# Will this change to a Trainium2 kernel pass its check?

The kernel runs 3 model parts in a row (amd135, samvit, qwen05) on the 8 cores of one Trainium2 chip. It is written with Tile and Bass and kept as a source tree under src/, which a build step joins into one file. The check builds it, runs it in the instruction-level simulator with the race detector on, and compares the outputs with a reference. The source before the change passes.

## The change

~~~diff
--- a/src/amd135/feed.py
+++ b/src/amd135/feed.py
@@ -13,14 +13,18 @@
         k.nc.tensor.wait_ge(s.summed, i + 1)
         norm.flip_blocks(k, sb.xn, i, FLIP[i])
     norm.keep_warm(k, 3, 6)
+    def wide(n, i):
+        name, signal = (("gate", s.gate_done), ("up", s.up_done))[i]
+        c = slice(512 * n, 512 * n + 512)
+        mlp.expand(k, n, lambda b: w[f"{name}{b // 2}"][:, b % 2, c], EXPAND[n % 2][i], signal, n == 0 and i == 0)
     def both(n):
-        for i, (name, signal) in enumerate((("gate", s.gate_done), ("up", s.up_done))):
-            c = slice(512 * n, 512 * n + 512)
-            mlp.expand(k, n, lambda b: w[f"{name}{b // 2}"][:, b % 2, c], EXPAND[n % 2][i], signal, n == 0 and i == 0)
+        wide(n, 0)
+        wide(n, 1)
     def down(n):
         mlp.contract(k, n, w[f"down{n}"], n == PIECES - 1)
-    both(0)
-    both(1)
+    for i in range(2):
+        wide(0, i)
+        wide(1, i)
     mlp.flip_hid(k, 0)
     both(2)
     down(0)
--- a/src/schedule.py
+++ b/src/schedule.py
@@ -87,25 +87,26 @@
         prologue(k, now(a0, "k"), now(a0, "q v"))
         k.odd = nc.sync.partition_id() % 2
         stream.small(k, "masks", s.masks, consts.half_masks(k))
-        stream.start(k, "stream", now(a0, "o"))
+        stream.start(k, "stream", now(a0, "o gate0"))
         transformer(
             k, (lambda: amd_heads.run(k, 0, a0), lambda: amd_attend.run(k, 0), lambda: amd_feed.run(k, 0, a0, False)),
-            ([], behind(s.scored, 1, now(a0, "gate0 gate1 gate2 up0 up1")),
-             behind(s.joined, 2, now(a0, "up2 down0 down1 down2 down3")), now(a1, "k q v o gate0 gate1 gate2")),
+            ([], behind(s.scored, 1, now(a0, "gate1 gate2 up0 up1")),
+             behind(s.joined, 2, now(a0, "up2 down0 down1 down2 down3")), now(a1, "k q v o gate0")),
             after=lambda: later_tables(k),
         )
         transformer(
             k, (lambda: amd_heads.run(k, 1, a1), lambda: amd_attend.run(k, 1), lambda: amd_feed.run(k, 1, a1, True)),
-            ([], behind(s.scored, 13, now(a1, "up0 up1 up2 down0")),
-             behind(s.joined, 4, now(a1, "down1 down2 down3")), now(w, "k q v o up0 up1 up2")),
+            ([], behind(s.scored, 13, now(a1, "gate1 gate2 up0 up1")),
+             behind(s.joined, 4, now(a1, "up2 down0 down1 down2 down3")), now(w, "k q v")),
             waiting=lambda: later_columns(k),
         )
         stream.small(k, "cache", s.cached, qwen_loads.cache_keys(k))
+        stream.start(k, "stream", now(w, "o up0"))
         transformer(
-            k, (lambda: sam_heads.run(k, w), lambda: sam_attend.run(k), None), ([], behind(s.scored, 25, now(w, "up3 up4 up5 down0"))),
-            shared=[k.sb.gather], waiting=lambda: qwen_cache.run(k), beside=lambda cc: exchange.gather_rows(k, cc, exchange.SLOTS, k.sb.xb[:]), between=lambda: store(k, outs[0]),
+            k, (lambda: sam_heads.run(k, w), lambda: sam_attend.run(k), None), ([], behind(s.scored, 25, now(w, "up1 up2 up3"))),
+            shared=[k.sb.gather], waiting=lambda: qwen_cache.run(k), beside=lambda cc: exchange.gather_rows(k, cc, exchange.SLOTS, k.sb.xb[:]),
         )
-        decode(k, w, behind(s.joined, 6, now(w, "down1 down2 down3 down4 down5")))
+        decode(k, w, behind(s.joined, 6, now(w, "down0 up4 down1 up5 down2 down3 down4 down5")))
 def decode(k, sam, loads):
     nc, q = k.nc, open_plan(k)
     w = qwen_loads.pieces(k)
@@ -113,6 +114,7 @@
         for t in (q.q_blocks, q.tile_max):
             nc.gpsimd.memset(t[:], 0.0)
         stream.start(k, "stream", loads)
+        store(k, k.outs[0])
         sam_feed.run(k, sam)
         stream.start(k, "stream", [(w[n], None, 0) for n in ("qkv", "past_v")])
         for n in ("gate", "up"):
~~~

## Review

The diff moves store(k, outs[0]) out of the between argument of the sam transformer in src/schedule.py and into decode as store(k, k.outs[0]), and it reorders the weight streams. This look opens src/schedule.py: what do store and transformer do, and what does the between argument run beside?

~~~text
$ cat -n src/schedule.py | sed -n '1,80p'
1	from types import SimpleNamespace
2	from concourse import mybir
3	from src.common import attention, consts, exchange, stream
4	from src.common.arena import open_arena
5	from src.common.signals import open_signals
6	from src.amd135 import attend as amd_attend
7	from src.amd135 import config as amd_config
8	from src.amd135 import feed as amd_feed
9	from src.amd135 import heads as amd_heads
10	from src.amd135 import loads as amd_loads
11	from src.samvit import attend as sam_attend
12	from src.samvit import config as sam_config
13	from src.samvit import feed as sam_feed
14	from src.samvit import heads as sam_heads
15	from src.samvit import loads as sam_loads
16	from src.qwen05 import attend as qwen_attend
17	from src.qwen05 import cache as qwen_cache
18	from src.qwen05 import feed as qwen_feed
19	from src.qwen05 import last as qwen_last
20	from src.qwen05 import loads as qwen_loads
21	from src.qwen05 import project as qwen_project
22	from src.qwen05.plan import open_plan
23	IN_ORDER = {mybir.EngineType.PE, mybir.EngineType.DVE, mybir.EngineType.SP, mybir.EngineType.Pool}
24	def gains_late(ins):
25	    sam = [(ins[f"samvit_{n}"][:], at) for n, at in (("g_a", sam_config.GAIN_A), ("b_a", sam_config.BIAS_A), ("g_m", sam_config.GAIN_M), ("b_m", sam_config.BIAS_M))]
26	    return [(src, at - 24) for src, at in sam + qwen_loads.vectors(ins)]
27	def prologue(k, first, rest):
28	    nc, sb, ins = k.nc, k.sb, k.ins
29	    nc.sync.dma_start(out=sb.xb[:], in_=ins["amd135_x"][:, :])
30	    consts.load_tables(k)
31	    for _, out, src in consts.gain_rows(sb.gains_raw, [(ins["amd135_g_a"][:, :], 0), (ins["amd135_g_m"][:, :], 12)]):
32	        nc.sync.dma_start(out=out, in_=src)
33	    stream.start(k, "stream", first)
34	    nc.sync.dma_start(out=sb.cos[:, 0, :], in_=ins["amd135_cos"][:, :])
35	    nc.sync.dma_start(out=sb.sin[:, 1, :], in_=ins["amd135_sin"][:, :])
36	    stream.start(k, "stream", rest)
37	    attention.prepare(k)
38	    nc.vector.memset(sb.ones_f[:], 1.0)
39	    nc.vector.memset(sb.gains_late[:], 0.0)
40	    nc.vector.tensor_copy(sb.x[:], sb.xb[:])
41	    consts.gains_to_columns(k, sb.gains_raw, 24, 0, 5)
42	    nc.scalar.copy(sb.cos[:, 1, :], sb.cos[:, 0, :])
43	    nc.scalar.mul(sb.sin[:, 0, :], sb.sin[:, 1, :], -1.0)
44	def later_tables(k):
45	    sb = k.sb
46	    late = consts.gain_rows(sb.gains_late, gains_late(k.ins)) + qwen_loads.turn_rows(k, sb.gains_late)
47	    stream.small(k, "late", k.s.late, late + sam_loads.bias_rows(k) + sam_loads.position_biases(k))
48	def later_columns(k):
49	    consts.gains_to_columns(k, k.sb.gains_late, 50, 24, 5)
50	    qwen_loads.turn_matrix(k)
51	    sam_loads.scale_positions(k)
52	def store(k, out):
53	    k.nc.sync.dma_start(out=out[:, :].rearrange("(r p) f -> p r f", r=8), in_=k.sb.gather[:])
54	def transformer(k, stages, loads, shared=(), beside=None, waiting=None, after=None, between=None):
55	    heads, attend, feed = stages
56	    with exchange.open_attention(k, shared) as cc:
57	        stream.start(k, "stream", loads[0])
58	        heads()
59	        exchange.send_heads(k, cc)
60	        if beside:
61	            beside(cc)
62	        if waiting:
63	            waiting()
64	        stream.start(k, "stream", loads[1])
65	        if after:
66	            after()
67	        attend()
68	        exchange.send_full_mix(k, cc)
69	        exchange.send_half_mix(k, cc)
70	    if between:
71	        between()
72	    if feed:
73	        stream.start(k, "stream", loads[2])
74	        feed()
75	        stream.start(k, "stream", loads[3])
76	def run(tc, ins, outs):
77	    nc = tc.nc
78	    arena = open_arena(nc)
79	    k = SimpleNamespace(tc=tc, nc=nc, ins=ins, outs=outs, arena=arena, sb=arena.sb, banks=arena.banks, whole=arena.whole, s=open_signals(tc))
80	    a0, a1, w = amd_loads.pieces(k, 0), amd_loads.pieces(k, 1), sam_loads.pieces(k)
~~~

These lines showed that store is a sync DMA reading sb.gather at line 53, and that between ran just after the open_attention block at lines 70-71; behind was not shown there. This look reads on in src/schedule.py through the second hunk: what do decode and behind put between the end of attention and the moved store?

~~~text
$ cat -n src/schedule.py | sed -n '80,150p'
80	    a0, a1, w = amd_loads.pieces(k, 0), amd_loads.pieces(k, 1), sam_loads.pieces(k)
81	    s = k.s
82	    def now(w, names):
83	        return [(w[n], None, 0) for n in names.split()]
84	    def behind(signal, count, loads):
85	        return [(loads[0][0], signal, count)] + loads[1:]
86	    with tc.manual_schedule(engines=IN_ORDER):
87	        prologue(k, now(a0, "k"), now(a0, "q v"))
88	        k.odd = nc.sync.partition_id() % 2
89	        stream.small(k, "masks", s.masks, consts.half_masks(k))
90	        stream.start(k, "stream", now(a0, "o"))
91	        transformer(
92	            k, (lambda: amd_heads.run(k, 0, a0), lambda: amd_attend.run(k, 0), lambda: amd_feed.run(k, 0, a0, False)),
93	            ([], behind(s.scored, 1, now(a0, "gate0 gate1 gate2 up0 up1")),
94	             behind(s.joined, 2, now(a0, "up2 down0 down1 down2 down3")), now(a1, "k q v o gate0 gate1 gate2")),
95	            after=lambda: later_tables(k),
96	        )
97	        transformer(
98	            k, (lambda: amd_heads.run(k, 1, a1), lambda: amd_attend.run(k, 1), lambda: amd_feed.run(k, 1, a1, True)),
99	            ([], behind(s.scored, 13, now(a1, "up0 up1 up2 down0")),
100	             behind(s.joined, 4, now(a1, "down1 down2 down3")), now(w, "k q v o up0 up1 up2")),
101	            waiting=lambda: later_columns(k),
102	        )
103	        stream.small(k, "cache", s.cached, qwen_loads.cache_keys(k))
104	        transformer(
105	            k, (lambda: sam_heads.run(k, w), lambda: sam_attend.run(k), None), ([], behind(s.scored, 25, now(w, "up3 up4 up5 down0"))),
106	            shared=[k.sb.gather], waiting=lambda: qwen_cache.run(k), beside=lambda cc: exchange.gather_rows(k, cc, exchange.SLOTS, k.sb.xb[:]), between=lambda: store(k, outs[0]),
107	        )
108	        decode(k, w, behind(s.joined, 6, now(w, "down1 down2 down3 down4 down5")))
109	def decode(k, sam, loads):
110	    nc, q = k.nc, open_plan(k)
111	    w = qwen_loads.pieces(k)
112	    with exchange.open_exchange(k, [q.rows_in, q.messages, q.parts, k.sb.gather], 4) as cc:
113	        for t in (q.q_blocks, q.tile_max):
114	            nc.gpsimd.memset(t[:], 0.0)
115	        stream.start(k, "stream", loads)
116	        sam_feed.run(k, sam)
117	        stream.start(k, "stream", [(w[n], None, 0) for n in ("qkv", "past_v")])
118	        for n in ("gate", "up"):
119	            nc.vector.memset(w[n][:, :, 608:640], 0.0)
120	        stream.start(k, "stream", [(w[n], None, 0) for n in ("o", "gate", "up", "down")])
121	        exchange.send(cc, 0, q.rows_in[:], k.sb.xb[1:32:2, :], "R (S b) f -> S b R f", q.rows_in[:])
122	        qwen_project.run(k, q, w)
123	        exchange.gather_rows(k, cc, 3, k.sb.xb[:])
124	        qwen_attend.run(k, q, w)
125	        exchange.send(cc, 1, q.messages[:].rearrange("p r a n -> p r (a n)"), q.message[:].rearrange("p a n -> p (a n)"), "R p f -> S p R f", q.messages[:], repeat=True)
126	        qwen_feed.run(k, q, w)
127	        exchange.send(cc, 2, q.parts[:], q.part[:], "R p f -> S p R f", q.parts[:], repeat=True)
128	        stream.pause(k, "pause", k.s.q_dve, 30)
129	        store(k, k.outs[1])
130	        qwen_last.run(k, q)
131	    nc.sync.dma_start(out=k.outs[2][:, :], in_=q.y[:])
~~~

These lines showed that behind hangs the wait on the first piece, that decode opens an exchange over k.sb.gather, and that the moved store would sit after memsets and a stream gated on s.joined 6, before gather_rows at line 123. From open_exchange and gather_rows: what does src/common/exchange.py shield gather with, and what writes it?

~~~text
$ cat -n src/common/exchange.py | sed -n '1,80p'
1	from src.common.kinds import CORES
2	GROUP = [list(range(CORES))]
3	SLOTS = 4
4	def open_exchange(k, shared, sems):
5	    return k.tc.collective(replica_groups=GROUP, shared_outs=[t[:] for t in shared], sems=sems)
6	def open_attention(k, more=()):
7	    sb = k.sb
8	    return open_exchange(k, [sb.kq, sb.vals, sb.mixF, sb.mixH, *more], SLOTS + len(more))
9	def send(cc, slot, out, src, pattern, acquire, repeat=False):
10	    how = {"repeat": pattern} if repeat else {"rearrange": pattern}
11	    inc = cc.remote_dma_broadcast_einops(out, src, remote_sem=cc.sems[slot], **how)
12	    cc.wait_inc(cc.sems[slot], inc, acquire=[acquire])
13	def send_heads(k, cc):
14	    sb = k.sb
15	    send(cc, 0, sb.kq[0:64], sb.send_kq[:], "R p S f -> S p R f", sb.kq[:])
16	    send(cc, 1, sb.vals[:], sb.send_v[:], "R p S f -> S p R f", sb.vals[:])
17	def send_full_mix(k, cc):
18	    send(cc, 2, k.sb.mixF[:], k.sb.mix_full[:], "R p S f -> S p R f", k.sb.mixF[:])
19	def send_half_mix(k, cc):
20	    send(cc, 3, k.sb.mixH[:], k.sb.mix_half[:], "R p S f -> S p R f", k.sb.mixH[:])
21	def gather_rows(k, cc, slot, src):
22	    send(cc, slot, k.sb.gather[:], src, "R p f -> S p R f", k.sb.gather[:], repeat=True)
~~~

Lines 4-5, 9-12 and 21-22 showed that the list handed to open_exchange becomes shared_outs, that gather_rows sends into gather, and that send names it in the acquire of wait_inc, but not which engine writes it. Hazard one is remote writes into gather while the store still reads; hazard two is a refusal of a read before acquire. Where does lib/concourse define collective, shared_outs and acquire?

~~~text
$ grep -rnE 'shared_outs|def collective|def wait_inc|def remote_dma_broadcast_einops' lib/concourse
(library or docs, not printed)
~~~

The grep pointed to lib/concourse/tile.py, with the shared_outs class field at line 692, wait_inc at 727 and the broadcast at 952. This look reads lines 676-755 of the class: does the collective's entry release shared outputs to the peers, and what becomes of a local read placed inside before any acquire?

~~~text
$ cat -n lib/concourse/tile.py | sed -n '676,755p'
(library or docs, not printed)
~~~

From the diff, over the whole of src/: which lines use gather, the tile that store reads at src/schedule.py line 53, and where is its memory placed?

~~~text
$ grep -rnE 'gather\b|gather_rows' src
src/schedule.py:53:    k.nc.sync.dma_start(out=out[:, :].rearrange("(r p) f -> p r f", r=8), in_=k.sb.gather[:])
src/schedule.py:106:            shared=[k.sb.gather], waiting=lambda: qwen_cache.run(k), beside=lambda cc: exchange.gather_rows(k, cc, exchange.SLOTS, k.sb.xb[:]), between=lambda: store(k, outs[0]),
src/schedule.py:112:    with exchange.open_exchange(k, [q.rows_in, q.messages, q.parts, k.sb.gather], 4) as cc:
src/schedule.py:123:        exchange.gather_rows(k, cc, 3, k.sb.xb[:])
src/common/arena.py:46:    "gather": ([128, 8, 768], BF),
src/common/exchange.py:21:def gather_rows(k, cc, slot, src):
src/common/exchange.py:22:    send(cc, slot, k.sb.gather[:], src, "R p f -> S p R f", k.sb.gather[:], repeat=True)
~~~

The class text showed an entry barrier with a wait on it that goes with the transfers, and acquire, among other effects, holding the core's subsequent accesses to the named buffers until the arrivals. The src/ grep showed every use of gather: store at line 53 reads it and gather_rows writes it, so hazard one concerns the second gather_rows. This look opens the broadcast at line 952 of lib/concourse/tile.py: does a send wait for, or refuse, local reads made inside the collective?

~~~text
$ cat -n lib/concourse/tile.py | sed -n '952,1030p'
(library or docs, not printed)
~~~

Lines 968-1009 of lib/concourse/tile.py take the trigger's entry-barrier wait from a helper (line 994) and held no explicit refusal of, or wait for, local reads; whether exact dependencies add a wait they did not show. For hazard one the question is what the entry signal waits for. Where do the docs say how the barrier treats reads of shared outputs made before or after entry?

~~~text
$ grep -rnE 'entry barrier|shared_outs|barrier'"'"'s signal' docs
(library or docs, not printed)
~~~

The docs grep pointed to docs/trainium-docs/programming-models/02-tile.md line 87, on listing a tile in the signal that allows other cores' writes into it; it did not show how a read after entry is treated. In lib/concourse/tile.py, where is the entry signal built, and is the release of shared_outs fixed at entry?

~~~text
$ grep -rnE 'release=|synchronizes=|entry barrier.*(read|access|wait)|(earlier|later|last) (reads|accesses)' lib/concourse/tile.py
(library or docs, not printed)
~~~

The grep pointed to lib/concourse/tile.py lines 2487 and 2500, where the shared buffers are handed to release at two alternative places; it did not show which instruction carries them. This look reads around them for hazard one: is that release a signal issued at entry, so that a store placed in the body stands behind it?

~~~text
$ cat -n lib/concourse/tile.py | sed -n '2446,2512p'
(library or docs, not printed)
~~~

Lines 2480-2488 of lib/concourse/tile.py showed the first entry signal, made when the collective opens, carrying the shared buffers as its release except on HBM pairs, so the moved store stands behind that release in program order. The diff sets the store behind stream.start in decode. From src/common/stream.py: on which queue do loads stand, and could loads or their waits order the store's completion before a later send, or block the queue?

~~~text
$ cat -n src/common/stream.py | sed -n '1,60p'
1	from src.common.arena import ring_piece
2	class Piece:
3	    def __init__(self, k, name, place, offset, shape, loads):
4	        self.tensor = ring_piece(k.nc, k.arena, name, offset, shape)
5	        self.place = place
6	        self.loads = [(cut(self.tensor), src) for cut, src in loads]
7	    def __getitem__(self, index):
8	        return self.tensor[index]
9	def rows_of(src):
10	    return src.rearrange("(b p) n -> p b n", p=128)
11	def whole(t):
12	    return t[:]
13	def head_rows(src):
14	    heads = src.rearrange("(j t e) n -> e j t n", j=4, t=3)
15	    return [
16	        (lambda t: t[0:64, 0:4, :], heads[:, :, 0, :]), (lambda t: t[64:128, 0:4, :], heads[:, :, 2, :]),
17	        (lambda t: t[0:64, 4:6, :], heads[:, 0:4:2, 1, :]), (lambda t: t[64:128, 4:6, :], heads[:, 1:4:2, 1, :]),
18	    ]
19	def start(k, name, loads):
20	    nc, done = k.nc, {}
21	    if not loads:
22	        return
23	    with k.tc.tile_critical(name=name, done=done):
24	        for piece, signal, count in loads:
25	            if signal is not None:
26	                nc.sync.wait_ge(signal, count)
27	            sem = k.s.ring[piece.place]
28	            for out, src in piece.loads:
29	                nc.sync.dma_start(out=out, in_=src).then_inc(sem, 16)
30	            done[(sem, 16 * len(piece.loads))] = [piece[:]]
31	def small(k, name, signal, loads):
32	    nc = k.nc
33	    tensors = {id(t): t for t, _, _ in loads}
34	    with nc.allow_non_contiguous_dma(reason="small rows"), k.tc.tile_critical(name=name, done={(signal, 16 * len(loads)): [t[:] for t in tensors.values()]}):
35	        for _, out, src in loads:
36	            nc.sync.dma_start(out=out, in_=src).then_inc(signal, 16)
37	def pause(k, name, signal, count):
38	    with k.tc.tile_critical(name=name, done={}):
39	        k.nc.sync.wait_ge(signal, count)
~~~

Lines 24-30 of stream.py showed loads on sync in list order, raising s.ring[piece.place], with nothing there tying a later send to the store. Hazards three, ring bytes or counts disturbed by the new order, and four, a wait blocking sync, stay open. Where does src/ set piece places and offsets, wait on ring counts, and raise joined or scored?

~~~text
$ grep -rnE 'Piece\(|ring_piece|ring\b|RING|PLACES?\b|s\.joined|s\.scored|OFFSET' src
src/qwen05/plan.py:2:from src.common.arena import RING, size_of
src/qwen05/plan.py:47:    for plan, at, end in ((EARLY, k.arena.start["send_kq"], k.arena.start["mix_full"]), (LATE, LATE_START, RING)):
src/qwen05/loads.py:13:    w["past_v"] = Piece(k, "qwen_past_v", 0, 8192, cache, cache_loads(ins["qwen05_v_past"]))
src/qwen05/loads.py:15:    w["qkv"] = Piece(k, "qwen_qkv", 1, 16384, [128, BLOCKS, 1152], qkv)
src/qwen05/loads.py:17:    w["o"] = Piece(k, "qwen_o", 2, 36864, [128, BLOCKS, WIDTH], [(lambda t, g=g: t[64 * g : 64 * g + 64], heads[g]) for g in range(2)])
src/qwen05/loads.py:19:        w[name] = Piece(k, f"qwen_{name}", place, at, [128, BLOCKS, 640], [(lambda t: t[:, :, 0:FF], rows_of(ins[f"qwen05_w_{name}"][:, :]))])
src/qwen05/loads.py:21:    w["down"] = Piece(k, "qwen_down", 5, 67328, [128, FF_BLOCKS, WIDTH], [
src/samvit/feed.py:44:    outproj.add_residual(k, sb.x, (0, 1), s.joined, 1, s.widened)
src/samvit/feed.py:62:        (s.joined, 2): [sb.mixT[:], w["o"][:]],
src/samvit/loads.py:8:        w[n] = Piece(k, f"sam_{n}", i, 9216 * i, [128, 6, 768], [(whole, rows_of(ins[f"samvit_w_{n}"][:, :]))])
src/samvit/loads.py:9:    w["o"] = Piece(k, "sam_o", 3, 27648, [128, 6, 768], head_rows(ins["samvit_w_o"][:, :]))
src/samvit/loads.py:12:        w[f"up{n}"] = Piece(k, f"sam_up{n}", 4 + n, 36864 + 6144 * n, [128, 6, 512], [(whole, rows_of(ins["samvit_w_up"][:, c]))])
src/samvit/loads.py:13:        w[f"down{n}"] = Piece(k, f"sam_down{n}", 10 + n, 73728 + 6144 * n, [128, 4, 768], [(whole, rows_of(ins["samvit_w_down"][c, :]))])
src/schedule.py:93:            ([], behind(s.scored, 1, now(a0, "gate0 gate1 gate2 up0 up1")),
src/schedule.py:94:             behind(s.joined, 2, now(a0, "up2 down0 down1 down2 down3")), now(a1, "k q v o gate0 gate1 gate2")),
src/schedule.py:99:            ([], behind(s.scored, 13, now(a1, "up0 up1 up2 down0")),
src/schedule.py:100:             behind(s.joined, 4, now(a1, "down1 down2 down3")), now(w, "k q v o up0 up1 up2")),
src/schedule.py:105:            k, (lambda: sam_heads.run(k, w), lambda: sam_attend.run(k), None), ([], behind(s.scored, 25, now(w, "up3 up4 up5 down0"))),
src/schedule.py:108:        decode(k, w, behind(s.joined, 6, now(w, "down1 down2 down3 down4 down5")))
src/common/arena.py:3:RING = 110592
src/common/arena.py:60:    at = RING
src/common/arena.py:75:def ring_piece(nc, arena, name, offset, shape, kind=BF):
src/common/arena.py:76:    assert offset + size_of(shape, kind) <= RING, name
src/common/stream.py:1:from src.common.arena import ring_piece
src/common/stream.py:4:        self.tensor = ring_piece(k.nc, k.arena, name, offset, shape)
src/common/stream.py:27:            sem = k.s.ring[piece.place]
src/common/signals.py:9:RING = 16
src/common/signals.py:12:    s.ring = [tc.alloc_semaphore(f"ring{i}") for i in range(RING)]
src/common/outproj.py:35:            last.then_inc(s.joined, 1)
src/common/attention.py:26:    last.then_inc(s.scored, 1)
src/common/attention.py:29:    nc.vector.wait_ge(s.scored, i + 1)
src/common/attention.py:127:        (s.scored, 12): [],
src/amd135/feed.py:48:    outproj.add_residual(k, sb.xn, (0, 1), s.joined, 1, s.summed)
src/amd135/feed.py:51:    outproj.add_residual(k, sb.x, (0, 1), s.joined, 1, s.widened)
src/amd135/feed.py:64:        (s.joined, 2): [sb.mixT[:], w["o"][:]],
src/amd135/loads.py:8:        w[n] = Piece(k, f"amd{layer}_{n}", i, BLOCK * i, [128, 6, 768], [(whole, rows_of(ins[f"amd135_w_{n}"][layer, :, :]))])
src/amd135/loads.py:9:    w["o"] = Piece(k, f"amd{layer}_o", 3, BLOCK * 3, [128, 6, 768], head_rows(ins["amd135_w_o"][layer, :, :]))
src/amd135/loads.py:13:            w[f"{name}{i}"] = Piece(k, f"amd{layer}_{name}{i}", place + i, at + 8192 * i, [128, 2, 2048], [(whole, rows)])
src/amd135/loads.py:16:        w[f"down{n}"] = Piece(k, f"amd{layer}_down{n}", 10 + n, DOWN + 6144 * n, [128, 4, 768], [(whole, rows)])
src/build.py:6:module's names by string (globals(), getattr on a module), assignments to another module's names.
~~~

The grep gave places and offsets: the sam pieces up and down use places 4+n and 10+n at 36864+6144n and 73728+6144n, so the reordered sam list does not overlap itself; joined is raised at outproj.py line 35. Full ring counts, the amd offsets behind BLOCK and the expand order stay open. The question now is whether peers' second gather is unordered with the moved store.

## Verdict

1. The change moves the first store from line 71 of src/schedule.py, ahead of decode, into decode's collective (line 112), after its stream. It also reorders loads and the expand work.
2. The store reads gather by a sync DMA (line 53). The src/ grep showed gather_rows as the writer, called at lines 106 and 123. Acquisition at exchange.py line 12 orders the store after the first gather.
3. Before, the store preceded open_exchange, which lists gather in shared_outs. The first entry signal at tile.py lines 2482-2488 carries those buffers as its release, except on HBM pairs, so the sends of that exchange, which stand behind its entry barrier, followed the read.
4. Now the read follows that release. The send at tile.py lines 989-1004 carries the issue token and, where it is the collective's first operation in a basic block, the entry wait; the lines read show no later signal from this core's store to its peers. A peer can reach line 123 while this store reads gather. The slot 0 message at line 121 passes between cores, but nothing read makes it wait for the store. The bodies of sam_feed and qwen_project were not read, so an indirect order through them is open but unlikely.
5. Loads: stream.py lines 24-30 keep list order; the sam pieces have separate places and bytes (samvit/loads.py lines 12-13), so that list likely holds. The joined 6 wait existed before. AMD ring reuse, expand order and PSUM banks remain open, weighed as lesser.
6. The remote write against the unguarded store weighs most: likely a data race.

Forecast: data race.

## The check

~~~text
tile_stack_amd135_samvit_qwen05.py: 31 modules, 1502 lines
E   concourse.bass_interp.WorkerRaceCondition: Worker process crashed during simulation: 1 (exit code 1), 2 (exit code 1), 3 (exit code 1), 4 (exit code 1), 5 (exit code 1), 6 (exit code 1), 7 (exit code 1), 8 (exit code 1)
E   Worker 1 raised bass_rust.RaceCondition: Multi-core race on timed_kernel/gather_135: prior op issued by core 0, current op issued by core 1 (detected on core 0)
E   WRITE(timed_kernel/gather_135) without proper synchronization with prior op READ(timed_kernel/gather_135) that updates DMAHW6_88 to 16, but this WRITE only waited on DMAHW6_88 >= 0. The prior op is SDMA packets on HWDGE queue of SP (qSPDynamicHW) engines 0,1,2,3,4,5,6,7,8,9,10,11,12,13,14,15 (#93 on engine 0).
E   Prior Instruction I-2473 :  SP DMACopy wait:S[DMAHOSTGEN0_88]>=80 out=[dt.bfloat16@out_0_set:[[768, 128], [98304, 8], [1, 768]]] in=[dt.bfloat16@timed_kernel/gather_135_set:[[6144, 128], [768, 8], [1, 768]]] queue=qSPDynamicHW mode=Copy oob_is_err=True cce_op=AluOpType.bypass single_packet=False ant_dge_precooked=True  update:S[DMAHW6_88]+=16 layer=timed_kernel
E   Current Instruction I-2885 :  PL RemoteDMABroadcastHostgenTriggerAnt wait:S[DMAHW6_88]>=16 out=[dt.bfloat16@timed_kernel/gather_135_set:[[6144, 128], [1, 6144]]] in=[dt.bfloat16@timed_kernel/xb_95_set:[[768, 128], [1, 768]]] contiguous_bytes=1536 remote_sem=165 remote_sem_name=collective_0_88 local_sem_update=SyncUpdate(sync_type='semaphore', id=185, ant_name='DMAHOSTGEN2_88', update_mode='sem-add-imm', update_value=16, update_reg=None) src_stride_d=0 src_stride_i=262144 src_stride_j=0 dst_stride_s=1536 dst_stride_i=262144 dst_stride_j=0 dim_i=128 dim_j=1 dst_shared=False cce=0 cce_dtype=0 replica_group_size=8 port_peer_only=False  layer=timed_kernel
E   Prior READ AP: PhysicalAccessPattern(ap=[[6144, 128], [768, 8], [1, 768]], offset=0, dtype=dt.bfloat16, dynamic_ap_info=None, memref='timed_kernel/gather_135', memsetref='timed_kernel/gather_135_set', shape_register=None, bass_ap=None)
E   Current WRITE AP: PhysicalAccessPattern(ap=[[6144, 128], [1, 768]], offset=768, dtype=dt.bfloat16, dynamic_ap_info=None, memref='timed_kernel/gather_135', memsetref='timed_kernel/gather_135_set', shape_register=None, bass_ap=None)
E   Shadow view of prior READ:954
E   Shadow view of current WRITE:857
E   Prior Instruction Traceback:
E     File "test_sim_stack_amd135_samvit_qwen05.py", line 1161, in test_tile_stack_amd135_samvit_qwen05
E       _rtest()
E     File "test_sim_stack_amd135_samvit_qwen05.py", line 867, in test_tile_stack_amd135_samvit_qwen05
E       _ret = tile_stack_amd135_samvit_qwen05_kernel(tc, ins, outs)
E     File "src/main.py:16, in tile_stack_amd135_samvit_qwen05_kernel
E       schedule__run(tc, ins, outs)
E     File "src/schedule.py:109, in schedule__run
E       schedule__decode(k, w, behind(s.joined, 6, now(w, "down0 up4 down1 up5 down2 down3 down4 down5")))
E     File "src/schedule.py:117, in schedule__decode
E       schedule__store(k, k.outs[0])
E     File "src/schedule.py:53, in schedule__store
E       k.nc.sync.dma_start(out=out[:, :].rearrange("(r p) f -> p r f", r=8), in_=k.sb.gather[:])
E   Current Instruction Traceback:
E     File "test_sim_stack_amd135_samvit_qwen05.py", line 1161, in test_tile_stack_amd135_samvit_qwen05
E       _rtest()
E     File "test_sim_stack_amd135_samvit_qwen05.py", line 867, in test_tile_stack_amd135_samvit_qwen05
E       _ret = tile_stack_amd135_samvit_qwen05_kernel(tc, ins, outs)
E     File "src/main.py:16, in tile_stack_amd135_samvit_qwen05_kernel
E       schedule__run(tc, ins, outs)
E     File "src/schedule.py:109, in schedule__run
E       schedule__decode(k, w, behind(s.joined, 6, now(w, "down0 up4 down1 up5 down2 down3 down4 down5")))
E     File "src/schedule.py:125, in schedule__decode
E       common_exchange__gather_rows(k, cc, 3, k.sb.xb[:])
E     File "src/common/exchange.py:22, in common_exchange__gather_rows
E       common_exchange__send(cc, slot, k.sb.gather[:], src, "R p f -> S p R f", k.sb.gather[:], repeat=True)
E     File "src/common/exchange.py:11, in common_exchange__send
E       inc = cc.remote_dma_broadcast_einops(out, src, remote_sem=cc.sems[slot], **how)
E     File "concourse/tile.py", line 989, in remote_dma_broadcast_einops
E     File "concourse/bass.py", line 830, in remote_dma_broadcast_einops
E   (The other workers' errors are in this exception's `raised`, and on stderr.)
1 failed
~~~

## Finding the cause

The output confirmed a race on gather: the store at src/schedule.py line 117 on core 0 against core 1's gather_rows send at line 125. One possible cure puts the store ahead of the entry signal. From the s.joined wait that gates the loads ahead of the store: what does src/samvit/feed.py count joined to, and does Pool take part?

~~~text
$ cat -n src/samvit/feed.py | sed -n '1,75p'
1	from src.common import mlp, norm, outproj
2	from src.common.kinds import ACT, BF
3	from src.common.mlp import DOWN, EXPAND, FLIP
4	from src.samvit.config import BIAS_M, EPS, GAIN_M, PIECES, ROW_UP, ROWS
5	def pe(k, w):
6	    s, sb = k.s, k.sb
7	    outproj.flip_full(k)
8	    outproj.join(k, w["o"], (0, 1, 2, 3))
9	    norm.keep_warm(k, 8, 6)
10	    outproj.flip_half(k)
11	    outproj.join(k, w["o"], (4, 5), ROWS["o"])
12	    norm.keep_warm(k, 12, 6)
13	    for i in range(2):
14	        k.nc.tensor.wait_ge(s.centered, i + 1)
15	        norm.flip_blocks(k, sb.xn, i, FLIP[i])
16	    def up(n):
17	        mlp.expand(k, n, lambda b: w[f"up{n}"][:, b, :], EXPAND[n % 2][0], s.up_done, n == 0, ROW_UP[n])
18	    def down(n):
19	        mlp.contract(k, n, w[f"down{n}"], n == PIECES - 1, ROWS["down"])
20	    up(0)
21	    up(1)
22	    for n in range(3):
23	        mlp.flip_hid(k, n)
24	        up(n + 2)
25	        down(n)
26	    mlp.flip_hid(k, 3)
27	    up(5)
28	    mlp.flip_hid(k, 4)
29	    down(3)
30	    down(4)
31	    mlp.flip_hid(k, 5)
32	    down(5)
33	def act(k):
34	    nc, s, sb = k.nc, k.s, k.sb
35	    outproj.mix_operand(k, nc.scalar.copy, nc.scalar.wait_ge, 0)
36	    outproj.mix_operand(k, nc.scalar.copy, nc.scalar.wait_ge, 1)
37	    for n in range(PIECES):
38	        nc.scalar.wait_ge(s.up_done, n + 1)
39	        if n >= 2:
40	            nc.scalar.wait_ge(s.hid_flipped, n - 1)
41	        nc.scalar.activation(sb.hid[:, n % 2, :], k.banks[EXPAND[n % 2][0]], ACT.Gelu_apprx_tanh).then_inc(s.hid_done, 1)
42	def dve(k, st, gain, bias):
43	    nc, s, sb = k.nc, k.s, k.sb
44	    outproj.add_residual(k, sb.x, (0, 1), s.joined, 1, s.widened)
45	    nc.vector.wait_ge(s.widened, 2)
46	    norm.moments(k, sb.x, st)
47	    norm.center(k, sb.x, sb.xn, st)
48	    for i in range(2):
49	        norm.gain_bias_blocks(k, sb.hT2, gain, bias, i, FLIP[i])
50	    for n in range(PIECES):
51	        nc.vector.wait_ge(s.hid_flipped, n + 1)
52	        ps = k.banks[FLIP[n % 2]][:, 0:256].bitcast(BF)
53	        nc.vector.tensor_copy(sb.hidT[:, n % 3].rearrange("p b t -> p (b t)"), ps).then_inc(s.hid_ready, 1)
54	    outproj.add_residual(k, sb.xb, DOWN, s.down_done, 2 * PIECES - 1, s.next_in)
55	def run(k, w):
56	    s, sb, bank = k.s, k.sb, k.whole
57	    st = sb.stats_m
58	    gain, bias = (sb.gains[:, c : c + 6] for c in (GAIN_M, BIAS_M))
59	    done = {
60	        (s.mix_flipped, 2): [sb.mixF[:], sb.mixH[:]],
61	        (s.mix_ready, 2): [],
62	        (s.joined, 2): [sb.mixT[:], w["o"][:]],
63	        (s.widened, 2): [],
64	        (s.aggregated, 2): [], (s.squared, 1): [], (s.scaled, 1): [sb.minus_half[:]], (s.pool_step, 1): [],
65	        (s.centered, 2): [st[:]],
66	        (s.flipped, 2): [sb.xn[:]],
67	        (s.operand, 2): [sb.gains[:]],
68	        (s.up_done, PIECES): [w[f"up{n}"][:] for n in range(PIECES)] + [sb.hT2[:]],
69	        (s.hid_done, PIECES): [bank[0], bank[2]],
70	        (s.hid_flipped, PIECES): [sb.hid[:], sb.tables[:]],
71	        (s.hid_ready, PIECES): [bank[4], bank[5]],
72	        (s.down_done, 2 * PIECES): [w[f"down{n}"][:] for n in range(PIECES)] + [sb.hidT[:], sb.rows[:], sb.ones[:]],
73	        (s.next_in, 2): [sb.x[:], sb.xb[:], bank[6], bank[7]],
74	    }
75	    with k.tc.tile_critical(name="sam_feed", done=done):
~~~

Lines 62 and 64 of src/samvit/feed.py showed joined counted to 2 and pool_step to 1 in this feed; they did not show pool_step's engine. One candidate cure opens the decode exchange after sam_feed. The earlier grep named LATE_START and two plans at line 47 of src/qwen05/plan.py: do the shared tiles overlay bytes that sam_feed uses?

~~~text
$ cat -n src/qwen05/plan.py | sed -n '1,60p'
1	from types import SimpleNamespace
2	from src.common.arena import RING, size_of
3	from src.common.kinds import BF, F32
4	from src.qwen05.config import BLOCKS, FF_BLOCKS, OWN, QKV_BLOCKS, TILES, TOKENS, WIDTH
5	EARLY = {
6	    "rows_in": ([OWN, 8, 768], BF),
7	    "messages": ([128, 8, 3, BLOCKS * OWN], BF),
8	    "parts": ([128, 8, BLOCKS * TOKENS], F32),
9	    "probsT": ([128, OWN, TILES + 1, 14], BF),
10	    "shifted": ([128, OWN, TILES + 1, 14], F32),
11	    "q_blocks": ([128, OWN, 16], BF),
12	    "tile_max": ([128, OWN, 32], BF),
13	    "message": ([128, 3, BLOCKS * OWN], BF),
14	    "part": ([128, BLOCKS * TOKENS], F32),
15	}
16	LATE_START = 76288
17	LATE = {
18	    "squares": ([OWN, 768], BF),
19	    "scale": ([OWN, 8], F32),
20	    "scale_diag": ([OWN, OWN], F32),
21	    "scale_all": ([128, OWN], F32),
22	    "xT": ([128, BLOCKS, OWN], F32),
23	    "hT": ([128, BLOCKS, OWN], BF),
24	    "scaled": ([128, QKV_BLOCKS, OWN], F32),
25	    "qkvT": ([128, QKV_BLOCKS, OWN], BF),
26	    "new_k": ([128, OWN, 128], BF),
27	    "row": ([64, 8], F32),
28	    "max_diag": ([64, 64], F32),
29	    "max_all": ([128, OWN, 32], F32),
30	    "tile_sum": ([128, OWN, 14], F32),
31	    "new_mix": ([128, OWN, 7], F32),
32	    "inverse": ([128, OWN, 14], F32),
33	    "mixT": ([128, BLOCKS, OWN], BF),
34	    "x1": ([128, BLOCKS, OWN], F32),
35	    "sq": ([128, BLOCKS, OWN], F32),
36	    "sum": ([128, 8], F32),
37	    "h": ([128, BLOCKS, OWN], F32),
38	    "bent": ([128, FF_BLOCKS * TOKENS], F32),
39	    "hidT": ([128, FF_BLOCKS, TOKENS], BF),
40	    "total": ([128, BLOCKS, 8, OWN], F32),
41	    "with_hi": ([128, BLOCKS, 8, OWN], F32),
42	    "yT": ([128, BLOCKS, 8, OWN], BF),
43	    "y": ([TOKENS, WIDTH], BF),
44	}
45	def open_plan(k):
46	    q = SimpleNamespace()
47	    for plan, at, end in ((EARLY, k.arena.start["send_kq"], k.arena.start["mix_full"]), (LATE, LATE_START, RING)):
48	        for name, (shape, kind) in plan.items():
49	            setattr(q, name, k.nc.alloc_sbuf_tensor_at(f"qwen_{name}", shape, kind, offset=k.arena.base + at))
50	            at += size_of(shape, kind)
51	        assert at <= end, (at, end)
52	    return q
~~~

The searches of src/ named src/common/arena.py line 46 for gather and line 60 for the place where offsets start; the plan borrows from it. Which tiles lie between send_kq and mix_full, and does gather have bytes of its own?

~~~text
$ cat -n src/common/arena.py | sed -n '1,80p'
1	from types import SimpleNamespace
2	from src.common.kinds import BF, BYTES, F32, U8
3	RING = 110592
4	RESIDENT = {
5	    "x": ([128, 768], F32),
6	    "xb": ([128, 768], BF),
7	    "xn": ([128, 896], BF),
8	    "hT": ([128, 6, 128], BF),
9	    "raw": ([128, 4, 384], BF),
10	    "turn_a": ([128, 2, 384], BF),
11	    "turn_b": ([128, 2, 384], BF),
12	    "turned": ([128, 4, 384], BF),
13	    "send_kq": ([64, 8, 448], BF),
14	    "send_v": ([128, 8, 130], BF),
15	    "kq": ([128, 8, 448], BF),
16	    "vals": ([128, 8, 130], BF),
17	    "probs": ([128, 8, 512], BF),
18	    "inverse": ([128, 12], F32),
19	    "mix_full": ([128, 8, 64], BF),
20	    "mix_half": ([64, 8, 64], BF),
21	    "mixF": ([128, 8, 64], BF),
22	    "mixH": ([64, 8, 64], BF),
23	    "mixT": ([128, 6, 128], BF),
24	    "hT2": ([128, 6, 128], BF),
25	    "gated": ([128, 2, 512], F32),
26	    "hid": ([128, 2, 512], BF),
27	    "hidT": ([128, 3, 4, 128], BF),
28	    "stats_a": ([128, 16], F32),
29	    "stats_m": ([128, 16], F32),
30	    "minus_half": ([128, 1], F32),
31	    "negmax": ([128, 12], BF),
32	    "tables": ([128, 4, 128], BF),
33	    "ones": ([128, 128], BF),
34	    "mask_half": ([128, 320], BF),
35	    "cos": ([128, 2, 32], BF),
36	    "sin": ([128, 2, 32], BF),
37	    "gains_raw": ([24, 128], BF),
38	    "gains_late": ([50, 128], BF),
39	    "gains": ([128, 80], F32),
40	    "rows": ([65, 2560], BF),
41	    "swap": ([128, 128], BF),
42	    "turn": ([128, 128], BF),
43	    "ones_f": ([128, 128], F32),
44	    "pos_full": ([128, 2, 256], BF),
45	    "pos_half": ([128, 256], BF),
46	    "gather": ([128, 8, 768], BF),
47	    "past_k": ([128, 2, 2, 16, 64], BF),
48	    "cacheT": ([128, 2, 2048], BF),
49	}
50	def size_of(shape, kind):
51	    size = BYTES[kind]
52	    for n in shape[1:]:
53	        size *= n
54	    return (size + 31) // 32 * 32
55	def open_arena(nc):
56	    base = (nc.sbuf_base + 31) // 32 * 32
57	    total = nc.sbuf_usable_end // 32 * 32 - base
58	    nc.alloc_sbuf_tensor("arena", [128, total], U8)
59	    put, start = SimpleNamespace(), {}
60	    at = RING
61	    for name, (shape, kind) in RESIDENT.items():
62	        start[name] = at
63	        setattr(put, name, nc.alloc_sbuf_tensor_at(name, shape, kind, offset=base + at))
64	        at += size_of(shape, kind)
65	    assert at <= total, (at, total)
66	    for i, name in enumerate(("ident", "flip", "mask_q", "mask_k")):
67	        setattr(put, name, put.tables[:, i, :])
68	    put.keys = put.kq[:, :, 0:256].rearrange("p r (s f) -> p r s f", s=2)
69	    put.queries = put.kq[:, :, 256:448]
70	    twos = [nc.alloc_psum_tensor(f"banks{i}{i + 1}", [128, 1024], F32) for i in (0, 2)]
71	    ones = [nc.alloc_psum_tensor(f"bank{i}", [128, 512], F32) for i in range(4, 8)]
72	    banks = [t[:, c : c + 512] for t in twos for c in (0, 512)] + [t[:] for t in ones]
73	    whole = [t[:] for t in twos for _ in range(2)] + [t[:] for t in ones]
74	    return SimpleNamespace(base=base, total=total, start=start, sb=put, banks=banks, whole=whole)
75	def ring_piece(nc, arena, name, offset, shape, kind=BF):
76	    assert offset + size_of(shape, kind) <= RING, name
77	    return nc.alloc_sbuf_tensor_at(name, shape, kind, offset=arena.base + offset)
~~~

Plan lines 5-8 and 47 put rows_in, messages and parts between send_kq and mix_full, and arena lines 46 and 60-64 give gather bytes of its own, so a later entry meets no sam_feed memory in those tables. A narrower cure opens a second exchange for gather alone. Does lib/concourse/tile.py say anything on nested collectives?

~~~text
$ grep -rnE '[Nn]ested|inside another|open at the same time|overlapping collective|two collectives|one collective|another collective' lib/concourse/tile.py
(library or docs, not printed)
~~~

Samvit feed line 64 named pool_step without its engine, which decides whether an entry signal placed after sam_feed stands behind long work on Pool. Over the whole of src/, which lines issue work on gpsimd or name pool_step?

~~~text
$ grep -rnE 'gpsimd|pool_step' src
src/qwen05/project.py:35:    nc.gpsimd.wait_ge(s.q_act, 2)
src/qwen05/project.py:36:    nc.gpsimd.tensor_tensor(st[:, 2:3], st[:, 0:1], st[:, 1:2], OP.add).then_inc(s.q_pool, 1)
src/qwen05/project.py:37:    nc.gpsimd.wait_ge(s.q_pool, 1)
src/qwen05/project.py:38:    nc.gpsimd.tensor_scalar(st[:, 3:4], st[:, 2:3], 1.0 / WIDTH, EPS, OP.mult, OP.add).then_inc(s.q_pool, 1)
src/qwen05/project.py:39:    nc.gpsimd.wait_ge(s.q_pool, 2)
src/qwen05/project.py:40:    nc.gpsimd.tensor_tensor(st[:, 4:5], st[:, 3:4], sb.minus_half[0:OWN], OP.pow).then_inc(s.q_pool, 1)
src/qwen05/project.py:41:    nc.gpsimd.wait_ge(s.q_pool, 3)
src/qwen05/project.py:42:    nc.gpsimd.tensor_scalar(q.scale_diag[:], sb.ident[0:OWN, 0:OWN], st[:, 4:5], None, OP.mult).then_inc(s.q_pool, 1)
src/qwen05/attend.py:44:    nc.gpsimd.wait_ge(s.q_dve, 17)
src/qwen05/attend.py:45:    nc.gpsimd.tensor_tensor(q.sum[:, 4:6], q.sum[:, 2:4], sb.minus_half[:].to_broadcast([128, 2]), OP.pow).then_inc(s.q_pool, 1)
src/samvit/feed.py:64:        (s.aggregated, 2): [], (s.squared, 1): [], (s.scaled, 1): [sb.minus_half[:]], (s.pool_step, 1): [],
src/samvit/heads.py:12:    done |= {(s.aggregated, 2): [], (s.squared, 1): [], (s.scaled, 1): [], (s.pool_step, 1): [], (s.centered, 2): [sb.xb[:]], (s.flipped, 2): []}
src/schedule.py:115:            nc.gpsimd.memset(t[:], 0.0)
src/common/norm.py:9:    nc.gpsimd.wait_ge(s.squared, 1)
src/common/norm.py:10:    nc.gpsimd.tensor_scalar(st[:, 1:2], st[:, 0:1], 1.0 / width, eps, OP.mult, OP.add).then_inc(s.pool_step, 1)
src/common/norm.py:11:    nc.gpsimd.wait_ge(s.pool_step, 1)
src/common/norm.py:12:    last = nc.gpsimd.tensor_tensor(st[:, 2:3], st[:, 1:2], k.sb.minus_half[0:n], OP.pow)
src/common/norm.py:14:        last.then_inc(s.pool_step, 1)
src/common/norm.py:15:        nc.gpsimd.wait_ge(s.pool_step, 2)
src/common/norm.py:16:        nc.gpsimd.tensor_scalar(st[:, 3:4], st[:, 2:3], 0.5, None, OP.mult).then_inc(s.pool_step, 1)
src/common/norm.py:17:        nc.gpsimd.wait_ge(s.pool_step, 3)
src/common/norm.py:18:        last = nc.gpsimd.tensor_tensor(st[:, 4:5], st[:, 3:4], st[:, 2:3], OP.mult)
src/common/norm.py:40:    nc.gpsimd.wait_ge(s.squared, 1)
src/common/norm.py:41:    nc.gpsimd.tensor_scalar(st[:, 14:15], st[:, 13:14], eps, None, OP.add).then_inc(s.pool_step, 1)
src/common/norm.py:42:    nc.gpsimd.wait_ge(s.pool_step, 1)
src/common/norm.py:43:    nc.gpsimd.tensor_tensor(st[:, 15:16], st[:, 14:15], k.sb.minus_half[:], OP.pow).then_inc(s.scaled, 1)
src/common/signals.py:3:    "squared scaled pool_step flipped operand "
src/common/attention.py:121:    k.nc.gpsimd.wait_ge(k.s.scaled, 1)
src/common/attention.py:122:    k.nc.gpsimd.memset(k.sb.queries[64:65], 0.0).then_inc(k.s.cleared, 1)
src/common/attention.py:140:    nc.gpsimd.memset(sb.kq[64:128], 0.0)
src/common/attention.py:141:    nc.gpsimd.memset(sb.kq[64:65, :, 0:256], 1.0)
src/amd135/feed.py:70:        (s.squared, 1): [], (s.scaled, 1): [sb.minus_half[:]], (s.pool_step, 3): [],
src/amd135/heads.py:10:    done |= {(s.squared, 1): [], (s.scaled, 1): [], (s.pool_step, 1): [], (s.flipped, 2): []}
~~~

The search of lib/concourse/tile.py pointed to line 2284, which refuses a collective inside another, so a separate inner exchange is out. The src/ search put Pool's samvit norm work at norm.py lines 40-43, so pool_step raises come from Pool in the lines shown. Does opening the decode exchange after the loads, store and sam_feed remove the race?

RaceCondition names gather: the prior read is the SP DMA of store (src/schedule.py line 117) on core 0, the current write is the gather_rows broadcast (line 125, exchange.py line 11) issued by core 1. The diff moved the store from between, ahead of open_exchange, into its body. The entry signal (tile.py lines 2482-2488) releases shared_outs, gather among them, ahead of the store, so the peers' permission says nothing of that read. The trigger's wait for DMAHW6_88 at 16 is core 1's wait on its own store; it is no wait for core 0's store. Opening the exchange behind the store makes each entry signal follow its own core's read. Placing it behind sam_feed keeps loads first and keeps the feed's Pool work ahead of that wait.

~~~diff
--- a/src/schedule.py
+++ b/src/schedule.py
@@ -110,12 +110,12 @@
 def decode(k, sam, loads):
     nc, q = k.nc, open_plan(k)
     w = qwen_loads.pieces(k)
+    for t in (q.q_blocks, q.tile_max):
+        nc.gpsimd.memset(t[:], 0.0)
+    stream.start(k, "stream", loads)
+    store(k, k.outs[0])
+    sam_feed.run(k, sam)
     with exchange.open_exchange(k, [q.rows_in, q.messages, q.parts, k.sb.gather], 4) as cc:
-        for t in (q.q_blocks, q.tile_max):
-            nc.gpsimd.memset(t[:], 0.0)
-        stream.start(k, "stream", loads)
-        store(k, k.outs[0])
-        sam_feed.run(k, sam)
         stream.start(k, "stream", [(w[n], None, 0) for n in ("qkv", "past_v")])
         for n in ("gate", "up"):
             nc.vector.memset(w[n][:, :, 608:640], 0.0)
~~~

The race on gather likely disappears, because the entry signal now follows the store on each core, and the check likely passes. The remaining risks are a later fault that the early stop hid, such as wrong values from the reordered expand work, or a scheduling refusal of the later entry.

~~~text
tile_stack_amd135_samvit_qwen05.py: 31 modules, 1502 lines
Relative error of output 0 in the simulator: 6.249e-03
Relative error of output 1 in the simulator: 7.863e-03
Relative error of output 2 in the simulator: 8.457e-03
1 passed
~~~

The fix was run again with one part left out at a time (lines of the changed kernel):
- src/schedule.py:113: needed; without it: E   concourse.bass_interp.WorkerFailure: Worker process crashed during simulation: 1 (exit code 1), 2 (exit code 1), 3 (exit code 1), 4 (exit code 1), 5 (exit code 1), 6 (exit code 1), 7 (exit code 1)
- src/schedule.py:114: needed; without it: E   concourse.bass_interp.WorkerRaceCondition: Worker process crashed during simulation: 1 (exit code 1), 2 (exit code 1), 3 (exit code 1), 4 (exit code 1), 5 (exit code 1), 7 (exit code 1), 8 (exit c

## Why

The change moved the outs[0] store, an SP DMA that reads gather (src/schedule.py line 53), from ahead of decode's open_exchange into its body. That exchange lists gather among its shared outputs; in lib/concourse/tile.py (lines 2480-2488), except on HBM pairs, a collective's first entry signal carries the shared buffers as its release, and here the store came after it. The failed run bears this out: its RaceCondition names core 0's read of gather by the store and core 1's gather_rows write, which had not waited for that read. The patch moved the memsets, the first load stream, the store and sam_feed ahead of open_exchange, and the check passed; that run alone does not isolate the store. In these runs the outs[0] store raced where it stood inside decode's open_exchange, ahead of gather_rows, and the check passed where it stood ahead of it.

Read before the verdict: src/schedule.py:1-80, src/schedule.py:80-150, src/common/exchange.py:1-80, lib/concourse/tile.py:676-755, lib/concourse/tile.py:952-1030, lib/concourse/tile.py:2446-2512, src/common/stream.py:1-60.
